# Will this change to a Trainium2 kernel pass its check?

The kernel runs 3 model parts in a row (siglip, confl, internlm) on the 8 cores of one Trainium2 chip. It is written with Tile and Bass and kept as a source tree under src/, which a build step joins into one file. The check builds it, runs it in the instruction-level simulator with the race detector on, and compares the outputs with a reference. The source before the change passes.

## The change

~~~diff
--- a/src/common/outputs.py
+++ b/src/common/outputs.py
@@ -8,6 +8,6 @@
     part = src.rearrange_multi_partition("(q i) w -> q i w", q=8)
     nc.gpsimd.remote_dma_broadcast_einops(every, part, remote_sem=sem, local_sem=s.sent, repeat="R q i w -> S (R i) q w")
 def store(eng, out, full):
-    view = lambda t: t.rearrange("(p r) c -> p (r c)", p=128)
+    view = lambda t: t.rearrange("(p r) c -> r p c", r=2)
     eng.dma_start(out=view(out), in_=view(full))
 
--- a/src/common/sems.py
+++ b/src/common/sems.py
@@ -1,5 +1,5 @@
 LOCAL = """zero up_pe up_act dn_pe dn_act dn_dve at_s at_m at_e at_p at_t
-at_c at_v at_x con_pool con_dve col_act fin fin1 fin2 res_in
+at_c at_v at_x con_pool con_dve col_act fin fin1 fin2 fin3 res_in
 vec_in2 vec_in3 n1_dve n1_pe n1_evd n1_act qk_pe qk_dve qk_act v_pe
 v_act v_dve res_pe res_act vec_in cst_dve vec_pe vec_dve rot_pe rot_dve
 rot_act tab_pe tab_dve tab_act glu_pe glu_act glu_dve cv_pe cv_dve cv_tr
--- a/src/internlm/scores.py
+++ b/src/internlm/scores.py
@@ -16,7 +16,6 @@
             x.then_inc(s.il_pe, 1)
         x = t.matmul(out[:, b, :], a["kTc"][:, b, :], a["qI"][:, b, :], start=b == 0, stop=b == B - 1, skip_group_check=True)
     x.then_inc(s.il_pe, 1)
-    hook()
     nc.scalar.wait_ge(s.il_pe, 6)
     nc.scalar.copy(a["sT"][:, :], ps).then_inc(s.il_act, 1)
     t.wait_ge(s.il_act, 1)
@@ -27,6 +26,7 @@
     for g in range(2):
         x = t.transpose(a.f32(3, 256)[:, g * 128 : g * 128 + 128], a["sT"][:, g * 128 : g * 128 + 128], a["ident32"][:, :])
     x.then_inc(s.il_pe, 1)
+    hook()
 def fresh(a):
     return a.bank[1][:, 256:258]
 def softmax(nc, a, s, gap):
--- a/src/schedule.py
+++ b/src/schedule.py
@@ -118,16 +118,21 @@
     warm(nc, a, 16, 0)
 def tail(nc, a, s, stream, ins, full):
     iplan.values(nc, a, stream, ins, 3)
-    outputs.send(nc, s, full[1], a["y1_1"][:, :], 1, s.yout1)
+    outputs.send(nc, s, full[2], a["y1_1"][:, :], 0, s.yout1)
     table(nc, a, ACT.Exp, 5)
     iqkv.project(nc, a, s, 6)
     iqkv.rotate(nc, a, s)
     scores.cached(nc, a, s, lambda: own.total(nc, a, s, 0, 5, 256))
     scores.softmax(nc, a, s, lambda: own.update(nc, a, s, 0, 5, 256, 0.5))
+    nc.sync.wait_ge(s.yout0, 16 * 8)
+    nc.sync.wait_ge(s.il_pe, 8)
+    nc.sync.nop().then_inc(s.fin, 1)
+    nc.scalar.wait_ge(s.yout1, 16 * 4)
+    nc.scalar.nop().then_inc(s.fin1, 1)
     own.average(nc, a, s, 0, 5)
     chain.final(nc, a, s, 0, 5)
     nc.gpsimd.wait_ge(s.y_dve, 4)
-    outputs.send(nc, s, full[1], a["y1_0"][:, :], 0, s.yout1)
+    outputs.send(nc, s, full[1], a["y1_0"][:, :], 0, s.yout0)
 def run(tc, ins, outs):
     nc = tc.nc
     ins = {n: t[(slice(None),) * len(t.shape)] for n, t in ins.items()}
@@ -136,8 +141,9 @@
         a.place(table)
     s, stream = Sems(tc), Stream(tc)
     vs, vc, vt = vectors.Vectors(), vectors.Columns(), vectors.Vectors()
-    full = [nc.dram_tensor(f"full{i}", list(o.shape), BF) for i, o in enumerate(outs[0:2])]
-    done = {(s.fin, 1): [full[0][:, :]], (s.fin1, 1): [full[1][:, :]], (s.fin2, 1): a.listed(None, range(8))}
+    rows = (outs[0], outs[1][0:256, :], outs[1][256:512, :])
+    full = [nc.dram_tensor(f"full{i}", list(o.shape), BF) for i, o in enumerate(rows)]
+    done = {(s.fin, 1): [full[0][:, :]], (s.fin1, 1): [full[2][:, :]], (s.fin3, 1): [full[1][:, :]], (s.fin2, 1): a.listed(None, range(8))}
     with tc.tile_critical(name="layers", done=done):
         prologue.first(nc, a, s, stream, ins, vs, vc, vt)
         prologue.later(nc, a, s, stream, ins)
@@ -147,13 +153,12 @@
         mix.project(nc, a, s, stream)
         mix.collect(nc, a, s)
         outputs.send_blocks(nc, s, a["y2all"][:, :, :], a["y2"][:, :], s.last)
-        for sem, fin in ((s.yout0, s.fin), (s.yout1, s.fin1)):
-            nc.sync.wait_ge(sem, 16 * 8)
-            nc.sync.nop().then_inc(fin, 1)
+        nc.scalar.wait_ge(s.yout0, 16 * 12)
+        nc.scalar.nop().then_inc(s.fin3, 1)
         nc.gpsimd.wait_ge(s.sent, 16 * (1 + 24 + 12 + 16 + 4 + 1))
         nc.gpsimd.wait_ge(s.last, 16)
         nc.gpsimd.nop().then_inc(s.fin2, 1)
-    for i in range(2):
-        outputs.store(nc.sync, outs[i], full[i])
+    for i in (0, 2, 1):
+        outputs.store(nc.sync, rows[i], full[i])
     nc.sync.dma_start(out=outs[2][:, :], in_=a["y2all"][:, :, :].rearrange("p q w -> p (q w)"))
 
~~~

## Review

The change splits the second output into full[1] and full[2], moves the waits into tail, and moves hook() in scores.cached. The first question is what src/schedule.py from line 86 to its end shows about the order of instructions around tail and run.

~~~text
$ cat -n src/schedule.py | sed -n '86,165p'
86	        keys.chunk(nc, a, s, stream, c, (2, 3))
87	    conv.norm(nc, a, s, C1)
88	    nc.tensor.wait_ge(s.kt_act, 10)
89	    for j, h in enumerate((1, 0)):
90	        conv.project(nc, a, s, stream, h, (40 + 4 * j, 30 + 2 * j, 10 + 2 * j), {})
91	    nc.tensor.wait_ge(s.cv_dve, 4)
92	    for h in (1, 0):
93	        got(h, 4, 1.0)
94	        go(h, 4, 3)
95	        out(h, 4)
96	        key(6 - h)
97	    up2 = lambda j, h, hooks: ff.up(nc, a, s, stream, h, "f2", 18 + 4 * j, 5, C("b_f2up"), cplan.F2UP, hooks)
98	    down2 = lambda j, h, hooks, later=None: ff.down(nc, a, s, stream, h, "f2", 18 + 4 * j, (48 + 4 * j, 34 + 4 * j, 14), cplan.F2DOWN, hooks, later)
99	    for t in range(2):
100	        iqkv.fold(nc, a, s, stream, C(f"ilm_g{t}"), t)
101	    up2(0, 1, {})
102	    down2(0, 1, {})
103	    up2(1, 0, {3: lambda: got(1, 5, 0.5)})
104	    def last_norm():
105	        own.average(nc, a, s, 1, 5)
106	        chain.final(nc, a, s, 1, 5)
107	        spread.square(nc, a, s)
108	    def last_spread():
109	        spread.average(nc, a, s, 11)
110	        spread.normalize(nc, a, s)
111	    rest = []
112	    down2(1, 0, {0: last_norm, 2: last_spread}, rest)
113	    spread.launch(nc, a, s)
114	    nc.gpsimd.wait_ge(s.gat[1], 96)
115	    for send in rest:
116	        send()
117	    key(7)
118	    warm(nc, a, 16, 0)
119	def tail(nc, a, s, stream, ins, full):
120	    iplan.values(nc, a, stream, ins, 3)
121	    outputs.send(nc, s, full[1], a["y1_1"][:, :], 1, s.yout1)
122	    table(nc, a, ACT.Exp, 5)
123	    iqkv.project(nc, a, s, 6)
124	    iqkv.rotate(nc, a, s)
125	    scores.cached(nc, a, s, lambda: own.total(nc, a, s, 0, 5, 256))
126	    scores.softmax(nc, a, s, lambda: own.update(nc, a, s, 0, 5, 256, 0.5))
127	    own.average(nc, a, s, 0, 5)
128	    chain.final(nc, a, s, 0, 5)
129	    nc.gpsimd.wait_ge(s.y_dve, 4)
130	    outputs.send(nc, s, full[1], a["y1_0"][:, :], 0, s.yout1)
131	def run(tc, ins, outs):
132	    nc = tc.nc
133	    ins = {n: t[(slice(None),) * len(t.shape)] for n, t in ins.items()}
134	    a = Arena(nc, plan.SLAB)
135	    for table in plan.tables():
136	        a.place(table)
137	    s, stream = Sems(tc), Stream(tc)
138	    vs, vc, vt = vectors.Vectors(), vectors.Columns(), vectors.Vectors()
139	    full = [nc.dram_tensor(f"full{i}", list(o.shape), BF) for i, o in enumerate(outs[0:2])]
140	    done = {(s.fin, 1): [full[0][:, :]], (s.fin1, 1): [full[1][:, :]], (s.fin2, 1): a.listed(None, range(8))}
141	    with tc.tile_critical(name="layers", done=done):
142	        prologue.first(nc, a, s, stream, ins, vs, vc, vt)
143	        prologue.later(nc, a, s, stream, ins)
144	        blocks(nc, a, s, stream, vs, vc, vt, full)
145	        tail(nc, a, s, stream, ins, full)
146	        mix.values(nc, a, s, stream)
147	        mix.project(nc, a, s, stream)
148	        mix.collect(nc, a, s)
149	        outputs.send_blocks(nc, s, a["y2all"][:, :, :], a["y2"][:, :], s.last)
150	        for sem, fin in ((s.yout0, s.fin), (s.yout1, s.fin1)):
151	            nc.sync.wait_ge(sem, 16 * 8)
152	            nc.sync.nop().then_inc(fin, 1)
153	        nc.gpsimd.wait_ge(s.sent, 16 * (1 + 24 + 12 + 16 + 4 + 1))
154	        nc.gpsimd.wait_ge(s.last, 16)
155	        nc.gpsimd.nop().then_inc(s.fin2, 1)
156	    for i in range(2):
157	        outputs.store(nc.sync, outs[i], full[i])
158	    nc.sync.dma_start(out=outs[2][:, :], in_=a["y2all"][:, :, :].rearrange("p q w -> p (q w)"))
~~~

The lines show both sends of the tail and the two sync waits after send_blocks at lines 149 to 152. In the changed kernel the last send raises yout0 instead. How does src/common/outputs.py shape a send, its destinations and the store?

~~~text
$ cat -n src/common/outputs.py | sed -n '1,30p'
1	def send(nc, s, full, src, h, sem):
2	    w = src.shape[1]
3	    for g in range(4):
4	        out = full[256 * h : 256 * h + 256, w * g : w * g + w].rearrange("(u r i) w -> r u i w", u=2, r=8)
5	        part = src[32 * g : 32 * g + 32, :].rearrange_multi_partition("(u i) w -> u i w", u=2)
6	        nc.gpsimd.remote_dma_broadcast_einops(out, part, remote_sem=sem, local_sem=s.sent, repeat="R u i w -> S R u i w")
7	def send_blocks(nc, s, every, src, sem):
8	    part = src.rearrange_multi_partition("(q i) w -> q i w", q=8)
9	    nc.gpsimd.remote_dma_broadcast_einops(every, part, remote_sem=sem, local_sem=s.sent, repeat="R q i w -> S (R i) q w")
10	def store(eng, out, full):
11	    view = lambda t: t.rearrange("(p r) c -> p (r c)", p=128)
12	    eng.dma_start(out=view(out), in_=view(full))
~~~

The tail passes a row index to outputs.send, and the change alters it from one to zero for y1_1. Where are yout0, yout1, fin, full and outputs used over the whole of src?

~~~text
$ grep -rnE 'yout|\bfin[0-9]?\b|full\b|outputs\.|\.sent\b|\.last\b' src
src/prologue.py:38:    iplan.last(nc, a, stream, ins)
src/schedule.py:20:def blocks(nc, a, s, stream, vs, vc, vt, full):
src/schedule.py:68:        outputs.send(nc, s, full[0], a[f"y0_{h}"][:, :], h, s.yout0)
src/schedule.py:119:def tail(nc, a, s, stream, ins, full):
src/schedule.py:121:    outputs.send(nc, s, full[1], a["y1_1"][:, :], 1, s.yout1)
src/schedule.py:130:    outputs.send(nc, s, full[1], a["y1_0"][:, :], 0, s.yout1)
src/schedule.py:139:    full = [nc.dram_tensor(f"full{i}", list(o.shape), BF) for i, o in enumerate(outs[0:2])]
src/schedule.py:140:    done = {(s.fin, 1): [full[0][:, :]], (s.fin1, 1): [full[1][:, :]], (s.fin2, 1): a.listed(None, range(8))}
src/schedule.py:144:        blocks(nc, a, s, stream, vs, vc, vt, full)
src/schedule.py:145:        tail(nc, a, s, stream, ins, full)
src/schedule.py:149:        outputs.send_blocks(nc, s, a["y2all"][:, :, :], a["y2"][:, :], s.last)
src/schedule.py:150:        for sem, fin in ((s.yout0, s.fin), (s.yout1, s.fin1)):
src/schedule.py:152:            nc.sync.nop().then_inc(fin, 1)
src/schedule.py:153:        nc.gpsimd.wait_ge(s.sent, 16 * (1 + 24 + 12 + 16 + 4 + 1))
src/schedule.py:154:        nc.gpsimd.wait_ge(s.last, 16)
src/schedule.py:155:        nc.gpsimd.nop().then_inc(s.fin2, 1)
src/schedule.py:157:        outputs.store(nc.sync, outs[i], full[i])
src/common/outputs.py:1:def send(nc, s, full, src, h, sem):
src/common/outputs.py:4:        out = full[256 * h : 256 * h + 256, w * g : w * g + w].rearrange("(u r i) w -> r u i w", u=2, r=8)
src/common/outputs.py:6:        nc.gpsimd.remote_dma_broadcast_einops(out, part, remote_sem=sem, local_sem=s.sent, repeat="R u i w -> S R u i w")
src/common/outputs.py:9:    nc.gpsimd.remote_dma_broadcast_einops(every, part, remote_sem=sem, local_sem=s.sent, repeat="R q i w -> S (R i) q w")
src/common/outputs.py:10:def store(eng, out, full):
src/common/outputs.py:12:    eng.dma_start(out=view(out), in_=view(full))
src/common/exchange.py:3:    return nc.gpsimd.remote_dma_broadcast_einops(out, src, remote_sem=sem, local_sem=s.sent, repeat="R p f -> S p R f")
src/common/exchange.py:5:    return nc.gpsimd.remote_dma_broadcast_einops(out, src, remote_sem=sem, local_sem=s.sent, rearrange="R (S i) u f -> S (R i) u f")
src/common/exchange.py:7:    i = nc.gpsimd.remote_sem_update_broadcast(sem, s.sent, release=list(bufs))
src/common/sems.py:2:at_c at_v at_x con_pool con_dve col_act fin fin1 fin2 res_in
src/common/sems.py:9:REMOTE = ["gat0", "gat1", "sct00", "sct01", "sct10", "sct11", "conv", "yout0", "yout1", "last", "free"]
src/build.py:3:The modules import each other as usual, by full path: "from src.common.arena import place", "from src.common import arena".
src/build.py:53:                sys.exit(f"{path_of(name)}:{n.lineno}: import src modules at the top of the file, by full path")
~~~

The change moves hook() in scores.cached from before the copy to after the transposes. What does src/internlm/scores.py do, which semaphores does it raise and what order does each engine see?

~~~text
$ cat -n src/internlm/scores.py | sed -n '1,75p'
1	from concourse import mybir
2	from src.internlm.config import B, SCALE
3	ALU = mybir.AluOpType
4	ACT = mybir.ActivationFunctionType
5	AX = mybir.AxisListType
6	LATE = 96
7	def cached(nc, a, s, hook):
8	    t, ps = nc.tensor, a.f32(2, 256)
9	    out = ps.rearrange("p (g b) -> p b g", g=2)
10	    t.wait_ge(s.il_dve, 2)
11	    for b in range(B):
12	        if b == LATE:
13	            t.wait_ge(s.il_dve, 3)
14	            for g in range(2):
15	                x = t.matmul(fresh(a)[:, g : g + 1], a["prod"][:, g * B : g * B + B], a["ones"][:, 0:1], start=True, stop=True, skip_group_check=True)
16	            x.then_inc(s.il_pe, 1)
17	        x = t.matmul(out[:, b, :], a["kTc"][:, b, :], a["qI"][:, b, :], start=b == 0, stop=b == B - 1, skip_group_check=True)
18	    x.then_inc(s.il_pe, 1)
19	    hook()
20	    nc.scalar.wait_ge(s.il_pe, 6)
21	    nc.scalar.copy(a["sT"][:, :], ps).then_inc(s.il_act, 1)
22	    t.wait_ge(s.il_act, 1)
23	    t.transpose(a.b16(6, B), a["vT"][:, :], a["ident"][:, :]).then_inc(s.il_pe, 1)
24	    nc.scalar.wait_ge(s.il_pe, 7)
25	    nc.scalar.copy(a["vN"][:, :], a.b16(6, B)).then_inc(s.il_act, 1)
26	    t.wait_ge(s.il_act, 2)
27	    for g in range(2):
28	        x = t.transpose(a.f32(3, 256)[:, g * 128 : g * 128 + 128], a["sT"][:, g * 128 : g * 128 + 128], a["ident32"][:, :])
29	    x.then_inc(s.il_pe, 1)
30	def fresh(a):
31	    return a.bank[1][:, 256:258]
32	def softmax(nc, a, s, gap):
33	    v, sc = a.f32(3, 256).rearrange("p (g s) -> p g s", g=2), nc.scalar
34	    d, m, sn, t = nc.vector, a["im"], fresh(a), a["isum"]
35	    d.wait_ge(s.il_pe, 8)
36	    d.tensor_reduce(m[:, 0:2], v, AX.X, ALU.max)
37	    d.drain()
38	    d.tensor_tensor(m[:, 0:2], m[:, 0:2], sn, ALU.max)
39	    d.drain()
40	    d.tensor_scalar(m[:, 2:4], m[:, 0:2], -SCALE, None, ALU.mult).then_inc(s.il_dve, 1)
41	    sc.wait_ge(s.il_dve, 4)
42	    for g in range(2):
43	        sc.activation(a["iP"][:, g, :], v[:, g, :], ACT.Exp, bias=m[:, 2 + g : 3 + g], scale=SCALE, accum_out=t[:, g : g + 1])
44	        x = sc.activation(t[:, 2 + g : 3 + g], sn[:, g : g + 1], ACT.Exp, bias=m[:, 2 + g : 3 + g], scale=SCALE)
45	    x.then_inc(s.il_act, 1)
46	    gap()
47	    d.wait_ge(s.il_act, 4)
48	    d.tensor_tensor(t[:, 4:6], t[:, 0:2], t[:, 2:4], ALU.add)
49	    d.drain()
50	    d.reciprocal(t[:, 6:8], t[:, 4:6])
51	    d.drain()
52	    for g in range(2):
53	        x = d.tensor_scalar(a["iPb"][:, g, :], a["iP"][:, g, :], t[:, 6 + g : 7 + g], None, ALU.mult)
54	    x.then_inc(s.il_dve, 1)
55	    for g in range(2):
56	        d.tensor_scalar(a["idiag"][:, g, :], a["ident"][:, :], t[:, 2 + g : 3 + g], t[:, 6 + g : 7 + g], ALU.mult, ALU.mult)
57	    nc.tensor.wait_ge(s.il_dve, 5)
58	    pt = a.b16(4, 256)
59	    for g in range(2):
60	        x = nc.tensor.transpose(pt[:, g * 128 : g * 128 + 128], a["iPb"][:, g, :], a["ident"][:, :])
61	    x.then_inc(s.il_pe, 1)
62	    d.wait_ge(s.il_pe, 9)
63	    d.tensor_copy(a["iPT"][:, :, :], pt.rearrange("p (g b) -> p b g", g=2)).then_inc(s.il_dve, 1)
~~~

Hazards: yout0 now carries both y0 and y1_0, so its 128 wait may be met by a mix of both; sync and scalar may block; hook() may lose a PSUM order. How do sends and stream stand in blocks?

~~~text
$ cat -n src/schedule.py | sed -n '1,80p'
1	from concourse import mybir
2	from src import prologue
3	from src.common import outputs, own, plan, vectors
4	from src.common.arena import Arena
5	from src.common.sems import Sems
6	from src.common.stream import Stream
7	from src.common.warm import table, warm
8	from src.confl import attn, chain, conv, ff, tables
9	from src.confl import plan as cplan
10	from src.confl import qkv as cqkv
11	from src.internlm import keys, mix, scores, spread
12	from src.internlm import plan as iplan
13	from src.internlm import qkv as iqkv
14	from src.siglip import attn as sattn
15	from src.siglip import chain as schain
16	from src.siglip import ff as sff
17	from src.siglip import start
18	ACT = mybir.ActivationFunctionType
19	BF = mybir.dt.bfloat16
20	def blocks(nc, a, s, stream, vs, vc, vt, full):
21	    S, C = (lambda n: a["vecS"][:, vs.col[n] :]), (lambda n: a["vecC"][:, vc.col[n] :])
22	    C1 = lambda n: C(n)[:, 0:1]
23	    key = lambda c: keys.chunk(nc, a, s, stream, c, (4, 7))
24	    got = lambda h, k, factor: chain.collect(nc, a, s, h, k, factor)
25	    take = lambda h: chain.handover(nc, a, s, h, 1, 288)
26	    go = lambda h, k, n: chain.settle(nc, a, s, h, k, n)
27	    out = lambda h, k: own.launch(nc, a, s, h, k, 256)
28	    def finish():
29	        vectors.keep(nc, a.f32(7, vs.w), a["vecS"][:, 0 : vs.w], (s.vec_pe, 2), s.vec_dve)
30	        for eng in (nc.scalar, nc.vector, nc.tensor):
31	            eng.wait_ge(s.vec_dve, 1)
32	    start.run(nc, a, s, stream, S("b_q"), finish)
33	    sattn.run(nc, a, s, stream)
34	    table(nc, a, ACT.Gelu_apprx_tanh, 0)
35	    schain.collect(nc, a, s, 0)
36	    schain.settle(nc, a, s, 0)
37	    own.launch(nc, a, s, 0, 0, 288)
38	    nc.tensor.wait_ge(s.at_x, 4)
39	    tables.norms(nc, a, s, stream)
40	    nc.vector.wait_ge(s.tab_act, 11)
41	    nc.tensor.wait_ge(s.tab_act, 11)
42	    prologue.columns(nc, a, s, vt, vc)
43	    schain.collect(nc, a, s, 1)
44	    up_bias = a["vecS"][:, vs.col["b_up"] : vs.col["b_up"] + 4], S("b_up_t")
45	    sff.up(nc, a, s, stream, 0, up_bias, {0: lambda: schain.settle(nc, a, s, 1), 1: lambda: own.launch(nc, a, s, 1, 0, 288)})
46	    tables.expand(nc, a, s, stream, a["taps"])
47	    cqkv.clear(nc, a, s)
48	    sff.down(nc, a, s, stream, 0, {})
49	    sff.up(nc, a, s, stream, 1, up_bias, {3: lambda: take(0), 4: lambda: go(0, 1, 0)})
50	    sff.down(nc, a, s, stream, 1, {1: lambda: out(0, 1)})
51	    table(nc, a, ACT.Silu, 1)
52	    tables.turn(nc, a, s)
53	    up1 = lambda h, hooks: ff.up(nc, a, s, stream, h, "f1", 10 + 4 * h, 2, C("b_f1up"), cplan.F1UP, hooks)
54	    down1 = lambda h, hooks: ff.down(nc, a, s, stream, h, "f1", 10 + 4 * h, (24 + 4 * h, 18 + 4 * h, 6), cplan.F1DOWN, hooks)
55	    up1(0, {2: lambda: take(1), 3: lambda: go(1, 1, 0)})
56	    down1(0, {0: lambda: out(1, 1)})
57	    nc.tensor.wait_ge(s.tab_dve, 3)
58	    key(0)
59	    up1(1, {1: lambda: got(0, 2, 0.5), 2: lambda: go(0, 2, 1), 3: lambda: own.launch(nc, a, s, 0, 2, 256, False)})
60	    down1(1, {})
61	    cqkv.project(nc, a, s, stream, 0, 3, (26, 6), C1, {1: lambda: got(1, 2, 0.5), 2: lambda: go(1, 2, 1)})
62	    out(1, 2)
63	    cqkv.rotate(nc, a, s, 0)
64	    cqkv.project(nc, a, s, stream, 1, 3, (26, 6), C1)
65	    table(nc, a, ACT.Exp, 2)
66	    cqkv.rotate(nc, a, s, 1)
67	    for h in range(2):
68	        outputs.send(nc, s, full[0], a[f"y0_{h}"][:, :], h, s.yout0)
69	    attn.run(nc, a, s, stream, 8, 4, (32, 26, 6))
70	    table(nc, a, ACT.Sigmoid, 3)
71	    for h in range(2):
72	        got(h, 3, 1.0)
73	        go(h, 3, 2)
74	        out(h, 3)
75	    key(1)
76	    nc.tensor.wait_ge(s.dn_act, 30)
77	    nc.tensor.wait_ge(s.dn_dve, 10)
78	    conv.glu(nc, a, s, stream, 0, 4, C1)
79	    key(2)
80	    conv.glu(nc, a, s, stream, 1, 4, C1)
~~~

The file src/internlm/scores.py shows il_pe raised to 8 by the g transposes at line 29. Where do sync instructions and il_pe occur over the whole of src, and what stands behind the new waits?

~~~text
$ grep -rnE 'nc\.sync|il_pe|\bsync\b' src
src/prologue.py:11:    nc.sync.wait_ge(*stream.at(splan.WV))
src/prologue.py:13:    pid = nc.sync.partition_id()
src/prologue.py:17:    vectors.load(nc.sync, vt, a["rowT"], s.vec_in3)
src/prologue.py:18:    vectors.load_columns(nc.sync, vc, a["colC"], s.vec_in2)
src/prologue.py:30:    nc.sync.wait_ge(s.v_pe, 4)
src/prologue.py:33:    nc.sync.wait_ge(s.vec_pe, 3)
src/prologue.py:34:    nc.sync.wait_ge(s.up_pe, 1)
src/prologue.py:36:    nc.sync.wait_ge(s.gat[1], 48)
src/prologue.py:41:    nc.sync.wait_ge(s.dn_pe, 40)
src/prologue.py:42:    nc.sync.wait_ge(s.conv, 16)
src/schedule.py:151:            nc.sync.wait_ge(sem, 16 * 8)
src/schedule.py:152:            nc.sync.nop().then_inc(fin, 1)
src/schedule.py:157:        outputs.store(nc.sync, outs[i], full[i])
src/schedule.py:158:    nc.sync.dma_start(out=outs[2][:, :], in_=a["y2all"][:, :, :].rearrange("p q w -> p (q w)"))
src/internlm/mix.py:16:    x.then_inc(s.il_pe, 1)
src/internlm/mix.py:17:    nc.vector.wait_ge(s.il_pe, 10)
src/internlm/mix.py:27:        x.then_inc(s.il_pe, 1)
src/internlm/mix.py:29:        eng.wait_ge(s.il_pe, 11 + n)
src/internlm/mix.py:45:    x.then_inc(s.il_pe, 1)
src/internlm/mix.py:46:    nc.vector.wait_ge(s.il_pe, 15)
src/internlm/spread.py:17:    nc.tensor.matmul(a.f32(BANK, 1), a["gsum"][:, :], a["mv"][:, 1, 0:1], start=True, stop=True).then_inc(s.il_pe, 1)
src/internlm/spread.py:20:    v.wait_ge(s.il_pe, 1)
src/internlm/plan.py:15:        stream.load(nc.sync, KEY[c], a["kTc"][:, KB * c : KB * c + KB, :], src[:, KB * c : KB * c + KB, :])
src/internlm/plan.py:18:    stream.load(nc.sync, VALS[c], a[f"v{c}"][:, :, :], src[:, VB * c : VB * c + VB, :])
src/internlm/plan.py:25:            stream.load(nc.sync, i, out, w[1024 * t : 1024 * t + 1024, :].rearrange("(p c) n -> p c n", c=8))
src/internlm/plan.py:29:    stream.load(nc.sync, WO, a["iw_o"][:, :, :], ins["internlm_w_o"].rearrange("(g p) n -> p g n", p=128))
src/internlm/scores.py:16:            x.then_inc(s.il_pe, 1)
src/internlm/scores.py:18:    x.then_inc(s.il_pe, 1)
src/internlm/scores.py:20:    nc.scalar.wait_ge(s.il_pe, 6)
src/internlm/scores.py:23:    t.transpose(a.b16(6, B), a["vT"][:, :], a["ident"][:, :]).then_inc(s.il_pe, 1)
src/internlm/scores.py:24:    nc.scalar.wait_ge(s.il_pe, 7)
src/internlm/scores.py:29:    x.then_inc(s.il_pe, 1)
src/internlm/scores.py:35:    d.wait_ge(s.il_pe, 8)
src/internlm/scores.py:61:    x.then_inc(s.il_pe, 1)
src/internlm/scores.py:62:    d.wait_ge(s.il_pe, 9)
src/internlm/qkv.py:30:        m and x.then_inc(s.il_pe, 1)
src/internlm/qkv.py:31:    nc.scalar.wait_ge(s.il_pe, 4)
src/internlm/qkv.py:45:    v.wait_ge(s.il_pe, 2)
src/internlm/qkv.py:47:    v.wait_ge(s.il_pe, 3)
src/common/sems.py:6:cv_act sent kt_pe kt_act il_pe il_dve il_act il_sq fold_dve il_fold
(45 lines in all)
~~~

The functions own.total and own.update run as hooks in the tail. Which banks, semaphores and engines does src/common/own.py use?

~~~text
$ cat -n src/common/own.py | sed -n '1,80p'
1	from concourse import mybir
2	from src.common import exchange
3	from src.common.exchange import ARRIVE
4	from src.common.rsqrt import rsqrt
5	ALU = mybir.AluOpType
6	BANK = 5
7	def total(nc, a, s, h, k, W):
8	    t, ps, recv, sel = nc.tensor, a.f32(BANK + h, W), a[f"recv{h}"], a["sel"]
9	    t.wait_ge(s.own_dve[h], 2 * k)
10	    for u in range(2):
11	        t.wait_ge(s.sct[h][u], ARRIVE * (k + 1))
12	        for g in range(4):
13	            i = t.matmul(ps[32 * g : 32 * g + 32, :], sel[:, u, :], recv[:, u, g * W : g * W + W], start=u == 0, stop=u == 1, skip_group_check=True)
14	    i.then_inc(s.own_pe[h], 1)
15	def prepare(nc, a, h, bias, factor=1.0):
16	    x = a["xown"][:, h, 0 : bias.shape[1]]
17	    nc.vector.scalar_tensor_tensor(x, bias, factor, x, ALU.mult, ALU.add)
18	def update(nc, a, s, h, k, W, factor=1.0):
19	    v, x = nc.vector, a["xown"][:, h, 0:W]
20	    v.drain()
21	    v.wait_ge(s.own_pe[h], 2 * k + 1)
22	    v.scalar_tensor_tensor(x, a.f32(BANK + h, W), factor, x, ALU.mult, ALU.add)
23	    v.drain()
24	    rows(nc, a, s, h, W)
25	def rows(nc, a, s, h, W):
26	    v, st, mv = nc.vector, a["st"][:, h, :], a["mv"][:, h, :]
27	    v.bn_stats(st, a["xown"][:, h, 0:W])
28	    v.drain()
29	    v.bn_aggr(mv, st)
30	    v.drain()
31	    v.scalar_tensor_tensor(mv[:, 1:2], mv[:, 0:1], mv[:, 0:1], mv[:, 1:2], ALU.mult, ALU.add).then_inc(s.own_dve[h], 1)
32	def average(nc, a, s, h, k):
33	    nc.tensor.wait_ge(s.own_dve[h], 2 * k + 1)
34	    nc.tensor.matmul(a.f32(BANK + h, 2), a["gsum"][:, :], a["mv"][:, h, :], start=True, stop=True).then_inc(s.own_pe[h], 1)
35	def moments(nc, a, s, h, k, eps):
36	    v, ps, tot = nc.vector, a.f32(BANK + h, 2), a["tot"][:, h, :]
37	    v.wait_ge(s.own_pe[h], 2 * k + 2)
38	    v.tensor_scalar(tot[:, 1:2], ps[:, 1:2], eps, None, ALU.add)
39	    v.drain()
40	    v.scalar_tensor_tensor(tot[:, 2:3], ps[:, 0:1], ps[:, 0:1], tot[:, 1:2], ALU.mult, ALU.subtract)
41	    return ps[:, 0:1], rsqrt(v, tot[:, 2:3], a["nw"][:, h, :, 0:1])
42	def normalize(nc, a, s, h, k, W, eps, gain, bias):
43	    v, xn, tmp, K = nc.vector, a[f"xn{h}"][:, 0:W], a[f"tmp{h}"][:, 0:W], W // 32
44	    mean, r = moments(nc, a, s, h, k, eps)
45	    v.scalar_tensor_tensor(tmp, a["xown"][:, h, 0:W], mean, gain, ALU.subtract, ALU.mult)
46	    v.drain()
47	    v.scalar_tensor_tensor(xn, tmp, r, bias, ALU.mult, ALU.add)
48	    v.drain()
49	    v.transpose(a[f"hsend{h}"][:, 0:W].rearrange("p (c t) -> p c t", c=K), xn.rearrange("p (q c) -> p c q", c=K)).then_inc(s.own_dve[h], 1)
50	def launch(nc, a, s, h, k, W, hold=True):
51	    nc.gpsimd.wait_ge(s.own_dve[h], 2 * k + 2)
52	    exchange.gather(nc, s, a[f"hall{h}"][:, :, 0:W], a[f"hsend{h}"][:, 0:W], s.gat[h])
53	    if hold:
54	        nc.gpsimd.wait_ge(s.gat[h], ARRIVE * (k + 1))
~~~

The hook own.total uses tensor and bank 5, against the transposes into banks 6 and 3. In lines 128 to 130 of src/schedule.py, chain.final is followed by gpsimd's wait for y_dve 4 and then the y1_0 send. What does src/confl/chain.py wait on and raise in final, collect and settle?

~~~text
$ cat -n src/confl/chain.py | sed -n '1,70p'
1	from src.common import own
2	from src.confl.config import EPS, W
3	MOVES = ((0, 0, 256, 0, 0), (1, 0, 32, 0, 256), (1, 32, 224, 1, 0), (2, 0, 64, 1, 224), (2, 64, 192, 2, 0), (3, 0, 96, 2, 192), (3, 96, 160, 3, 0))
4	def collect(nc, a, s, h, k, factor):
5	    own.total(nc, a, s, h, k, W)
6	    own.update(nc, a, s, h, k, W, factor)
7	def handover(nc, a, s, h, k, Ws):
8	    v, t, x, y, ps = nc.vector, nc.tensor, a["xown"][:, h, :], a[f"y0_{h}"], a.f32(own.BANK + h, Ws)
9	    own.total(nc, a, s, h, k, Ws)
10	    v.drain()
11	    v.wait_ge(s.own_pe[h], 2 * k + 1)
12	    v.tensor_tensor(y[:, :], ps, x[:, 0:Ws], own.ALU.add).then_inc(s.y_dve, 1)
13	    t.wait_ge(s.y_dve, h + 1)
14	    for g, lo, n, src, first in MOVES:
15	        i = t.matmul(ps[32 * g : 32 * g + 32, lo : lo + n], a["ident"][:, 32 * src : 32 * src + 32], y[:, first : first + n], start=True, stop=True, skip_group_check=True)
16	    i.then_inc(s.hand_pe, 1)
17	    v.wait_ge(s.hand_pe, h + 1)
18	    v.tensor_copy(x[:, 0:W], ps[:, 0:W])
19	    v.drain()
20	    own.rows(nc, a, s, h, W)
21	def norm(a, n):
22	    return (a["normL"][:, 2 * n, :], a["normL"][:, 2 * n + 1, :]) if n < 4 else (a["normO"][:, 0, :], a["normO"][:, 1, :])
23	def settle(nc, a, s, h, k, n):
24	    own.average(nc, a, s, h, k)
25	    own.normalize(nc, a, s, h, k, W, EPS, *norm(a, n))
26	    own.prepare(nc, a, h, a["biasL"][:, n, :], (0.5, 1.0, 1.0, 0.5)[n])
27	def final(nc, a, s, h, k):
28	    v, x, tmp, (gain, bias) = nc.vector, a["xown"][:, h, 0:W], a[f"tmp{h}"][:, 0:W], norm(a, 4)
29	    mean, r = own.moments(nc, a, s, h, k, EPS)
30	    v.scalar_tensor_tensor(tmp, x, mean, gain, own.ALU.subtract, own.ALU.mult)
31	    v.drain()
32	    v.scalar_tensor_tensor(a[f"y1_{h}"][:, :], tmp, r, bias, own.ALU.mult, own.ALU.add).then_inc(s.y_dve, 1)
~~~

The changed kernel waits yout0 at 128 on sync and 192 on scalar. The file src/common/exchange.py has gather, scatter and a release update, as lines 3 to 7 showed. How is ARRIVE set?

~~~text
$ cat -n src/common/exchange.py | sed -n '1,30p'
1	ARRIVE = 16
2	def gather(nc, s, out, src, sem):
3	    return nc.gpsimd.remote_dma_broadcast_einops(out, src, remote_sem=sem, local_sem=s.sent, repeat="R p f -> S p R f")
4	def scatter(nc, s, out, src, sem):
5	    return nc.gpsimd.remote_dma_broadcast_einops(out, src, remote_sem=sem, local_sem=s.sent, rearrange="R (S i) u f -> S (R i) u f")
6	def credit(nc, s, sem, *bufs):
7	    i = nc.gpsimd.remote_sem_update_broadcast(sem, s.sent, release=list(bufs))
8	    assert i.ins.remote_sem_inc() == ARRIVE, i.ins.remote_sem_inc()
~~~

src/common/exchange.py line 1 sets ARRIVE to 16 for one broadcast. A further open point is whether moved waits on sync or scalar block the input streams. Which waits do src/prologue.py and its loads put ahead of the tail on sync, at lines 1 to 50?

~~~text
$ cat -n src/prologue.py | sed -n '1,50p'
1	from src.common import consts, vectors
2	from src.confl import plan as cplan
3	from src.internlm import plan as iplan
4	from src.siglip import entry, qkv
5	from src.siglip import plan as splan
6	def first(nc, a, s, stream, ins, vs, vc, vt):
7	    splan.vectors(vs, ins)
8	    vectors.load(nc.scalar, vs, a["rowS"], s.vec_in)
9	    splan.load(nc, a, stream, ins)
10	    consts.make(nc, a, s)
11	    nc.sync.wait_ge(*stream.at(splan.WV))
12	    splan.load_rest(nc, a, s, stream, ins)
13	    pid = nc.sync.partition_id()
14	    cplan.load(nc, a, stream, ins, pid)
15	    cplan.vectors(vc, vt, ins, pid)
16	    iplan.vectors(vc, vt, ins)
17	    vectors.load(nc.sync, vt, a["rowT"], s.vec_in3)
18	    vectors.load_columns(nc.sync, vc, a["colC"], s.vec_in2)
19	    nc.tensor.wait_ge(s.con_dve, 1)
20	    ps, loaded = a.f32(7, vs.w), (s.vec_in, 16 * len(vs.loads))
21	    vectors.columns(nc, a, vs, a["rowS"], ps, loaded, s.vec_pe, slice(0, 18))
22	    nc.scalar.wait_ge(s.vec_pe, 1)
23	    nc.scalar.copy(a["biasA"][:, :], ps[:, 0:9])
24	    nc.scalar.copy(a["gainA"][:, :], ps[:, 9:18]).then_inc(s.col_act, 1)
25	    qkv.clear(nc, a, s)
26	    entry.residual_load(nc, a, s, ins, nc.gpsimd.partition_id())
27	    nc.tensor.wait_ge(s.col_act, 1)
28	    vectors.columns(nc, a, vs, a["rowS"], ps, loaded, s.vec_pe, slice(18, None))
29	def later(nc, a, s, stream, ins):
30	    nc.sync.wait_ge(s.v_pe, 4)
31	    iplan.values(nc, a, stream, ins, 0)
32	    iplan.keys(nc, a, stream, ins, range(2))
33	    nc.sync.wait_ge(s.vec_pe, 3)
34	    nc.sync.wait_ge(s.up_pe, 1)
35	    iplan.keys(nc, a, stream, ins, range(2, 7))
36	    nc.sync.wait_ge(s.gat[1], 48)
37	    iplan.weights(nc, a, stream, ins)
38	    iplan.last(nc, a, stream, ins)
39	    iplan.keys(nc, a, stream, ins, range(7, 8))
40	    iplan.values(nc, a, stream, ins, 2)
41	    nc.sync.wait_ge(s.dn_pe, 40)
42	    nc.sync.wait_ge(s.conv, 16)
43	    iplan.values(nc, a, stream, ins, 1)
44	def columns(nc, a, s, vt, vc):
45	    vectors.columns(nc, a, vt, a["rowT"], a.f32(4, vt.w), (s.vec_in3, 16 * len(vt.loads)), s.vec_pe)
46	    vectors.keep(nc, a.f32(4, vt.w), a["taps"][:, :], (s.vec_pe, 3), s.vec_dve)
47	    vectors.keep(nc, a["colC"][:, 0 : vc.w], a["vecC"][:, 0 : vc.w], (s.vec_in2, 16 * len(vc.loads)), s.vec_dve)
48	    for eng in (nc.scalar, nc.vector):
49	        eng.wait_ge(s.vec_dve, 3)
~~~

src/prologue.py shows no sync load after the tail. The order between the yout0 increments of two cores has not been shown by any line so far. The spread functions and warm precede the tail; what gpsimd waits does launch in src/internlm/spread.py leave before the y1_1 send?

~~~text
$ cat -n src/internlm/spread.py | sed -n '1,40p'
1	from concourse import mybir
2	from src.common import exchange
3	from src.common.rsqrt import rsqrt
4	from src.internlm.config import EPS
5	ALU = mybir.AluOpType
6	AX = mybir.AxisListType
7	BANK = 6
8	def square(nc, a, s):
9	    v, y, tmp = nc.vector, a["y1_1"][:, :], a["tmp1"][:, 0:256]
10	    v.drain()
11	    v.tensor_tensor(tmp, y, y, ALU.mult)
12	    v.drain()
13	    v.tensor_reduce(a["mv"][:, 1, 0:1], tmp, AX.X, ALU.add).then_inc(s.il_sq, 1)
14	def average(nc, a, s, own_done):
15	    nc.tensor.wait_ge(s.il_sq, 1)
16	    nc.tensor.wait_ge(s.own_dve[1], own_done)
17	    nc.tensor.matmul(a.f32(BANK, 1), a["gsum"][:, :], a["mv"][:, 1, 0:1], start=True, stop=True).then_inc(s.il_pe, 1)
18	def normalize(nc, a, s):
19	    v, tot, xn = nc.vector, a["tot"][:, 1, :], a["xn1"][:, 0:256]
20	    v.wait_ge(s.il_pe, 1)
21	    v.tensor_scalar(tot[:, 1:2], a.f32(BANK, 1), -1.0 / 256, -EPS, ALU.mult, ALU.add)
22	    r = rsqrt(v, tot[:, 1:2], a["nw"][:, 1, :, 0:1])
23	    v.drain()
24	    v.tensor_scalar(xn, a["y1_1"][:, :], r, None, ALU.mult)
25	    v.drain()
26	    v.transpose(a["hsend1"][:, 0:256].rearrange("p (c t) -> p c t", c=8), xn.rearrange("p (q c) -> p c q", c=8)).then_inc(s.il_dve, 1)
27	def launch(nc, a, s):
28	    nc.gpsimd.wait_ge(s.il_dve, 1)
29	    exchange.gather(nc, s, a["hall1"][:, :, 0:256], a["hsend1"][:, 0:256], s.gat[1])
~~~

src/internlm/spread.py lines 27 to 29 show one wait and a gather ahead of the y1_1 send; no line read makes a sender wait for the y0 arrivals on another core. Does the check report a race on yout0?

## Verdict

1. The change splits the second output into full[1] and full[2], gives y1_1 yout1 alone, and puts y1_0 on yout0, which also carries y0 from line 68 of src/schedule.py.
2. Before, yout0 had just the two y0 sends and each wait asked for the full total. A send makes four broadcasts of 16, so 2 x 4 x 16 = 128.
3. Now sync waits for yout0 at 128 in the tail, while y1_0 brings 4 x 16 = 64 more, to 192. That y1_0 send follows gpsimd's wait for y_dve 4 (line 129), raised by chain.final on vector. It does not follow sync's wait on its own core or on another. A core that runs ahead can raise yout0 elsewhere before 128 has been waited for there, so y1_0 can fill the count for y0. The il_pe 8 wait on sync holds back sync alone.
4. The hook move delays own.total on tensor; it uses bank 5 and own_pe, cached uses banks 1, 2, 3 and 6, and il_pe counts stay the same. No conflict was found.
5. Sync's last load, values 3, precedes its new waits. Scalar waits for y1_1 sends that precede its later work, so no cycle was found.
6. Open: the fin3 semaphore limit, the store view, and whether earlier exchanges order y0 before y1_0 in the detector. The yout0 race weighs most and likely fires.

Forecast: semaphore race.

## The check

~~~text
tile_stack_siglip_confl_internlm.py: 41 modules, 1421 lines
E   concourse.bass_interp.WorkerRaceCondition: Worker process crashed during simulation: 1 (exit code 1), 2 (exit code 1), 3 (exit code 1), 5 (exit code 1), 6 (exit code 1), 7 (exit code 1), 8 (exit code 1)
E   Worker 1 raised bass_rust.SemaphoreRace: core 0 (I-3493) increments semaphore 179:yout0 from 128 to 130 and is ordered neither after SP (I-3470)'s wait for it >= 128 nor after core 7 (I-2091) (incremented it to 2), core 7 (I-2092) (incremented it to 4), core 0 (I-2091) (incremented it to 6), core 0 (I-2092) (incremented it to 8), core 0 (I-2093) (incremented it to 10), core 0 (I-2094) (incremented it to 12), core 0 (I-2095) (incremented it to 14), core 0 (I-2096) (incremented it to 16), core 0 (I-2097) (incremented it to 18), core 0 (I-2098) (incremented it to 20), core 7 (I-2093) (incremented it to 22), core 7 (I-2094) (incremented it to 24), core 7 (I-2095) (incremented it to 26), core 7 (I-2096) (incremented it to 28), core 2 (I-2091) (incremented it to 30), core 3 (I-2091) (incremented it to 32), core 2 (I-2092) (incremented it to 34), core 7 (I-2097) (incremented it to 36), core 2 (I-2093) (incremented it to 38), core 3 (I-2092) (incremented it to 40), core 2 (I-2094) (incremented it to 42), core 3 (I-2093) (incremented it to 44), core 2 (I-2095) (incremented it to 46), core
E   (The other workers' errors are in this exception's `raised`, and on stderr.)
1 failed
~~~

## Finding the cause

The check names SemaphoreRace: core 0's I-3493 raises yout0 from 128 to 130, ordered neither after SP's wait for 128 nor after earlier increments. Can a further fresh semaphore be taken?

~~~text
$ cat -n lib/concourse/tile_rust.pyi | sed -n '730,756p'
(library or docs, not printed)
~~~

A gather semaphore is a possible carrier for y1_0. Where are gat, sct, conv and free raised and waited for over the whole of src?

~~~text
$ grep -rnE 's\.gat|s\.sct|s\.conv\b|s\.free|s\.last|ARRIVE' src
src/prologue.py:36:    nc.sync.wait_ge(s.gat[1], 48)
src/prologue.py:42:    nc.sync.wait_ge(s.conv, 16)
src/schedule.py:114:    nc.gpsimd.wait_ge(s.gat[1], 96)
src/schedule.py:155:        outputs.send_blocks(nc, s, a["y2all"][:, :, :], a["y2"][:, :], s.last)
src/schedule.py:159:        nc.gpsimd.wait_ge(s.last, 16)
src/internlm/mix.py:2:from src.common.exchange import ARRIVE
src/internlm/mix.py:34:    sem, rounds = ((s.sct[1][0], 7), (s.sct[1][1], 7), (s.conv, 2), (s.free, 2))[n]
src/internlm/mix.py:35:    return sem, ARRIVE * rounds
src/internlm/spread.py:29:    exchange.gather(nc, s, a["hall1"][:, :, 0:256], a["hsend1"][:, 0:256], s.gat[1])
src/internlm/qkv.py:3:from src.common.exchange import ARRIVE
src/internlm/qkv.py:25:    t.wait_ge(s.gat[1], ARRIVE * arrived)
src/common/mlp.py:3:from src.common.exchange import ARRIVE
src/common/mlp.py:7:    t.wait_ge(s.gat[h], ARRIVE * arrived)
src/common/mlp.py:48:    exchange.scatter(nc, s, a[f"recv{h}"][:, u : u + 1, 0:D], a[f"part{h}"][:, u : u + 1, 0:D], s.sct[h][u])
src/common/own.py:3:from src.common.exchange import ARRIVE
src/common/own.py:11:        t.wait_ge(s.sct[h][u], ARRIVE * (k + 1))
src/common/own.py:52:    exchange.gather(nc, s, a[f"hall{h}"][:, :, 0:W], a[f"hsend{h}"][:, 0:W], s.gat[h])
src/common/own.py:54:        nc.gpsimd.wait_ge(s.gat[h], ARRIVE * (k + 1))
src/common/exchange.py:1:ARRIVE = 16
src/common/exchange.py:8:    assert i.ins.remote_sem_inc() == ARRIVE, i.ins.remote_sem_inc()
src/confl/conv.py:3:from src.common.exchange import ARRIVE
src/confl/conv.py:14:    t.wait_ge(s.gat[h], ARRIVE * arrived)
src/confl/conv.py:42:    exchange.gather(nc, s, a["cstall"][:, :, :], mv[:, :, :].rearrange("p t z -> p (t z)"), s.conv)
src/confl/conv.py:45:    v.wait_ge(s.conv, ARRIVE)
src/confl/qkv.py:3:from src.common.exchange import ARRIVE
src/confl/qkv.py:12:    t.wait_ge(s.gat[h], ARRIVE * arrived)
src/siglip/attn.py:14:    exchange.credit(nc, s, s.free, *(a[n][:] for n in ("recv0", "recv1", "hall0", "hall1")))
src/siglip/attn.py:15:    nc.gpsimd.wait_ge(s.free, exchange.ARRIVE)
~~~

The printed message from worker 1 names yout0. Does check.log show other errors from other workers, on yout1 or another semaphore or memory?

~~~text
$ grep -rnE '(?o)Worker [0-9] raised.{0,200}|(SemaphoreRace|RaceCondition): core.{0,120}|emaphore [0-9]+:[a-z0-9]+' check.log
29:bass_rust.SemaphoreRace: core 7 (I-3493) increments semaphore 179:yout0 from 128 to 130 and is ordered neither after SP (I-3470)'s wait for it >= 128 nor after core 7 (I-2091) (incremented it to 2), core 7 (I-2092) (incremented it to 4), core 7 (I-2093) (incremented it to 6), core 7 (I-2094) (incremented it to 8), c
45:bass_rust.SemaphoreRace: core 7 (I-3493) increments semaphore 179:yout0 from 128 to 130 and is ordered neither after SP (I-3470)'s wait for it >= 128 nor after core 7 (I-2091) (incremented it to 2), core 7 (I-2092) (incremented it to 4), core 7 (I-2093) (incremented it to 6), core 7 (I-2094) (incremented it to 8), c
59:bass_rust.SemaphoreRace: core 6 (I-3493) increments semaphore 179:yout0 from 128 to 130 and is ordered neither after SP (I-3470)'s wait for it >= 128 nor after core 7 (I-2091) (incremented it to 2), core 7 (I-2092) (incremented it to 4), core 7 (I-2093) (incremented it to 6), core 7 (I-2094) (incremented it to 8), c
73:bass_rust.SemaphoreRace: core 0 (I-3493) increments semaphore 179:yout0 from 128 to 130 and is ordered neither after SP (I-3470)'s wait for it >= 128 nor after core 7 (I-2091) (incremented it to 2), core 7 (I-2092) (incremented it to 4), core 0 (I-2091) (incremented it to 6), core 0 (I-2092) (incremented it to 8), c
87:bass_rust.SemaphoreRace: core 5 (I-3493) increments semaphore 179:yout0 from 128 to 130 and is ordered neither after SP (I-3470)'s wait for it >= 128 nor after core 7 (I-2091) (incremented it to 2), core 7 (I-2092) (incremented it to 4), core 7 (I-2093) (incremented it to 6), core 7 (I-2094) (incremented it to 8), c
101:bass_rust.SemaphoreRace: core 4 (I-3493) increments semaphore 179:yout0 from 128 to 130 and is ordered neither after SP (I-3470)'s wait for it >= 128 nor after core 7 (I-2091) (incremented it to 2), core 7 (I-2092) (incremented it to 4), core 7 (I-2093) (incremented it to 6), core 7 (I-2094) (incremented it to 8), 
115:bass_rust.SemaphoreRace: core 2 (I-3493) increments semaphore 179:yout0 from 128 to 130 and is ordered neither after SP (I-3470)'s wait for it >= 128 nor after core 7 (I-2091) (incremented it to 2), core 7 (I-2092) (incremented it to 4), core 7 (I-2093) (incremented it to 6), core 7 (I-2094) (incremented it to 8), 
130:E   Worker 1 raised bass_rust.SemaphoreRace: core 0 (I-3493) increments semaphore 179:yout0 from 128 to 130 and is ordered neither after SP (I-3470)'s wait for it >= 128 nor after core 7 (I-2091) (incremented it to 2), core 7 (I-2092) (incremented it to 4), core 0 (I-2091) (incremented it to 6), core 0 (I-2092) (in
~~~

The errors, as far as they are printed, name no semaphore but yout0. This patch asks whether a fresh semaphore of its own for y1_0 clears the race.

SemaphoreRace on yout0: a core's own or another core's I-3493 raises yout0 from 128 to 130, ordered neither after SP's wait for 128 nor after the earlier increments. The change moved the y1_0 send at the end of tail in src/schedule.py from yout1 to yout0. The y0 sends in blocks, line 68, already bring 2 x 4 x 16 = 128 to yout0, and the new sync wait in tail asks for exactly that. The y1_0 send follows gpsimd's wait for y_dve 4, and nothing makes it follow the sync wait for 128 on the receiving cores. Its increments can therefore fill a count meant for y0. The scalar wait for 16 * 12 = 192 asks for the total of both transfers.

~~~diff
--- a/src/common/sems.py
+++ b/src/common/sems.py
@@ -6,7 +6,7 @@
 cv_act sent kt_pe kt_act il_pe il_dve il_act il_sq fold_dve il_fold
 fold_pe fold_w fold_k hand_pe y_dve""".split()
 HALVES = ["own_pe", "own_dve"]
-REMOTE = ["gat0", "gat1", "sct00", "sct01", "sct10", "sct11", "conv", "yout0", "yout1", "last", "free"]
+REMOTE = ["gat0", "gat1", "sct00", "sct01", "sct10", "sct11", "conv", "yout0", "yout1", "yout2", "last", "free"]
 class Sems:
     def __init__(self, tc):
         for n in LOCAL:
--- a/src/schedule.py
+++ b/src/schedule.py
@@ -132,7 +132,7 @@
     own.average(nc, a, s, 0, 5)
     chain.final(nc, a, s, 0, 5)
     nc.gpsimd.wait_ge(s.y_dve, 4)
-    outputs.send(nc, s, full[1], a["y1_0"][:, :], 0, s.yout0)
+    outputs.send(nc, s, full[1], a["y1_0"][:, :], 0, s.yout2)
 def run(tc, ins, outs):
     nc = tc.nc
     ins = {n: t[(slice(None),) * len(t.shape)] for n, t in ins.items()}
@@ -153,7 +153,7 @@
         mix.project(nc, a, s, stream)
         mix.collect(nc, a, s)
         outputs.send_blocks(nc, s, a["y2all"][:, :, :], a["y2"][:, :], s.last)
-        nc.scalar.wait_ge(s.yout0, 16 * 12)
+        nc.scalar.wait_ge(s.yout2, 16 * 4)
         nc.scalar.nop().then_inc(s.fin3, 1)
         nc.gpsimd.wait_ge(s.sent, 16 * (1 + 24 + 12 + 16 + 4 + 1))
         nc.gpsimd.wait_ge(s.last, 16)
~~~

The kernel likely passes: yout0, yout1 and yout2 then each carry one transfer group whose full count, 128, 64 and 64, is the wait. A remaining risk is that the pool of semaphores has no id left for yout2, which would be refused at the build.

~~~text
tile_stack_siglip_confl_internlm.py: 41 modules, 1421 lines
Relative error of output 0 in the simulator: 3.649e-03
Relative error of output 1 in the simulator: 4.975e-03
Relative error of output 2 in the simulator: 6.490e-03
1 passed
~~~

The fix was run again with one part left out at a time (lines of the changed kernel):
- src/common/sems.py:9: needed; without it: E   AttributeError: 'common_sems__Sems' object has no attribute 'yout2'. Did you mean: 'yout0'?
- src/schedule.py:135: needed; without it: E   concourse.bass_interp.WorkerRaceCondition: Worker process crashed during simulation: 1 (exit code 1), 2 (exit code 1), 3 (exit code 1), 4 (exit code 1), 5 (exit code 1), 6 (exit code 1), 7 (exit c
- src/schedule.py:156: needed; without it: E   concourse.bass_interp.DeadlockException: Deadlock detected!

## Why

In src/schedule.py the change moved the y1_0 send in tail from yout1 to yout0. The y0 sends in blocks bring yout0 to 128, which the sync wait now in tail asks for; the y1_0 send follows gpsimd's wait for y_dve 4, not that wait. The check reported SemaphoreRace: core 0's I-3493 raised yout0 from 128 to 130, ordered neither after SP's wait for 128 nor after the listed earlier increments. With y1_0 on its own yout2 and a scalar wait for 64, the rest of the change passed; with the send back on yout0, WorkerRaceCondition returned, in a line cut before any semaphore's name.

In these runs, the output sends held where each wait on yout0, yout1 or yout2 asked for the total of all sends on it, and failed where yout0 was waited for at 128 while y1_0 sends not ordered after that wait raised it further.

Read before the verdict: src/schedule.py:86-165, src/common/outputs.py:1-30, src/internlm/scores.py:1-75, src/schedule.py:1-80, src/common/own.py:1-80, src/confl/chain.py:1-70, src/common/exchange.py:1-30, src/prologue.py:1-50, src/internlm/spread.py:1-40.
